# Will this change to a Trainium2 kernel pass its check?

The kernel runs 3 model parts in a row (gemma270, modernb, openelm) on the 8 cores of one Trainium2 chip. It is written with Tile and Bass and kept as a source tree under src/, which a build step joins into one file. The check builds it, runs it in the instruction-level simulator with the race detector on, and compares the outputs with a reference. The source before the change passes.

## The change

~~~diff
--- a/src/common/consts.py
+++ b/src/common/consts.py
@@ -37,6 +37,9 @@
 def where(core):
     table = core.nc.inline_tensor(row_positions(), name="row_positions")
     core.nc.gpsimd.dma_start(out=core.tile("where")[:], in_=tokens.own(core, table[:, :, :], core.pool_pid))
+def mine_load(core):
+    table = core.nc.inline_tensor(np.repeat(np.eye(CORES, dtype=np.float32)[:, None, :], P, axis=1), name="mine")
+    return core.tile("mine"), [((slice(0, P),), tokens.own(core, table[:, :, :]))]
 def table_load(core):
     table = core.nc.inline_tensor(np.concatenate([rotation(), owners()], axis=1), name="tables")
     return core.tile("tables"), [((slice(0, P),), table[:, :])]
--- /dev/null
+++ b/src/common/to_first.py
@@ -0,0 +1,22 @@
+from concourse import mybir
+from concourse.libnrt import CoreAddress, get_dma_mask_from_physical
+from concourse.replica_groups import logical_to_physical_core_id
+from src.common.hw import ALL_CORES, CORES
+NODE = 128
+def route(rank, first):
+    here, there = (logical_to_physical_core_id(x) for x in (first + rank, first))
+    return CoreAddress.from_physical(there), get_dma_mask_from_physical(here, there)
+def to_first(core, whole, place, src, then=None):
+    tc = core.tc
+    with tc.collective(replica_groups=ALL_CORES, shared_outs=[whole[:]], sems=1) as cc:
+        for arm in tc.SwitchCoreId([mybir.EngineType.Pool], n=NODE):
+            rank = arm.logical % CORES
+            first = arm.logical - rank
+            to, engines = route(rank, first)
+            cc.remote_dma(place(rank), src, remote_sem=cc.sems[0], pid=to.pnc, routing_id=to.rid, dma_engine_mask=engines)
+            if rank == 0:
+                total = sum(route(r, first)[1].bit_count() for r in range(CORES))
+                cc.wait_inc(cc.sems[0], total, acquire=[whole[:]])
+                if then:
+                    then()
+
--- a/src/gemma270/output.py
+++ b/src/gemma270/output.py
@@ -1,6 +1,6 @@
 from src.common.arena import view
-from src.common.exchange import Exchange
 from src.common.hw import BF16
+from src.common.to_first import to_first
 from src.gemma270.config import DIM_TILES
 def finish(core, g):
     core.nc.vector.tensor_copy(core.tile("g.y")[:, :, g.cols], core.tile("g.x" + g.tag)[:])
@@ -13,15 +13,9 @@
         for k in range(DIM_TILES):
             nc.tensor.transpose(ps[0:n, k, :], part[:, k, s, :], core.tile("ident")[:])
         nc.vector.tensor_copy(rows[:, s, :], ps[0:n].rearrange("p k f -> p (k f)"))
-    gather(core, "y0" + g.tag, rows[:].rearrange("p s f -> p (s f)"), [n, 1280])
-def gather(core, name, rows, shape):
-    whole = core.nc.dram_tensor(f"gather_{name}", [8, *shape], BF16)
-    core.gathered[name] = whole
-    ex = Exchange(core, [whole], 1)
-    ex.gather(whole[:, :, :], rows, "R p f -> S R p f", whole)
-    ex.close()
-def store(core, g):
-    out = core.outs[0][:, :].rearrange("(i r s) f -> r i (s f)", r=8, s=2)
-    part = out[:, g.first // 2 : (g.first + g.size) // 2, :]
-    core.nc.sync.dma_start(out=part, in_=core.gathered["y0" + g.tag][:, :, :])
+    whole = nc.dram_tensor("y0" + g.tag, [8 * g.size, 640], BF16)
+    place = whole[:, :].rearrange("(i r s) f -> r i (s f)", r=8, s=2)
+    out = core.outs[0][8 * g.first : 8 * (g.first + g.size), :]
+    store = lambda: nc.gpsimd.dma_start(out=out, in_=whole[:, :])
+    to_first(core, whole, lambda r: place[r], rows[:].rearrange("p s f -> p (s f)"), store)
 
--- a/src/modernb/output.py
+++ b/src/modernb/output.py
@@ -1,6 +1,6 @@
 from src.common.arena import view
 from src.common.hw import BF16
-from src.gemma270.output import gather
+from src.common.to_first import to_first
 from src.modernb.config import DIM_TILES, TOKENS
 def send(core):
     nc, y, rows = core.nc, core.tile("m.y"), core.tile("m.y_rows")
@@ -8,8 +8,8 @@
     for k in range(DIM_TILES):
         nc.tensor.transpose(ps[0:TOKENS, k, :], y[:, k, :], core.tile("ident")[:])
     nc.vector.tensor_copy(rows[:], ps[0:TOKENS].rearrange("p k f -> p (k f)"))
-    gather(core, "y1", rows[:], [TOKENS, 768])
-def store(core):
-    out = core.outs[1][:, :].rearrange("(i r) f -> r i f", r=8)
-    core.nc.sync.dma_start(out=out, in_=core.gathered["y1"][:, :, :])
+    whole = nc.dram_tensor("y1", [8 * TOKENS, 768], BF16)
+    place = whole[:, :].rearrange("(i r) f -> r i f", r=8)
+    store = lambda: nc.gpsimd.dma_start(out=core.outs[1][:, :], in_=whole[:, :])
+    to_first(core, whole, lambda r: place[r], rows[:], store)
 
--- a/src/openelm/ffn.py
+++ b/src/openelm/ffn.py
@@ -1,13 +1,13 @@
 from src.common.arena import view
-from src.common.exchange import Exchange
 from src.common.hw import ACT, ALU, BF16, P
 from src.common.matmul import chain, cols
+from src.common.to_first import to_first
 from src.openelm.config import ALL_SEQS, DIM_TILES, HIDDEN, SEQS
 def ffn(core):
     nc, w = core.nc, core.stream
     h = core.tile("o.h2_all")[:].rearrange("p r (k c) -> p k r c", c=SEQS)
     hid, part, parts = core.tile("o.hid"), core.tile("o.part"), core.tile("o.parts")
-    ex = Exchange(core, [parts], 1)
+    nc.gpsimd.memset(parts[:], 0.0)
     first = 0
     for f, m in enumerate(HIDDEN):
         ps = view(core.arena.bank((4, 5, 6, 0)[f], [2 * ALL_SEQS]), 2, ALL_SEQS)
@@ -20,7 +20,6 @@
     ps = view(core.arena.bank(3, [DIM_TILES * ALL_SEQS]), DIM_TILES, ALL_SEQS)
     for o in range(DIM_TILES):
         chain(core, ps[:, o, :], [(w["o.w_down"][0:m, f, cols(o)], hid[0:m, f, :]) for f, m in enumerate(HIDDEN)])
-    nc.vector.tensor_copy(part[:], ps.rearrange("p o n -> p (o n)"))
-    ex.gather(parts[:], part[:], "R p f -> S p R f", parts)
-    ex.close()
+    nc.vector.tensor_tensor(part[:], ps.rearrange("p o n -> p (o n)"), core.tile("o.x2_own")[:], ALU.add)
+    to_first(core, parts, lambda r: parts[:, r, :], part[:])
 
--- a/src/openelm/output.py
+++ b/src/openelm/output.py
@@ -1,6 +1,6 @@
 from src.common import transpose
 from src.common.arena import view
-from src.common.hw import ALU, BF16
+from src.common.hw import BF16
 from src.common.matmul import chain
 from src.openelm.config import ALL_SEQS, DIM_TILES, SEQS
 def finish(core):
@@ -8,11 +8,9 @@
     parts, y, rows = core.tile("o.parts"), core.tile("o.y"), core.tile("o.y_rows")
     total = core.arena.bank(0, [288])
     chain(core, total[:, 0:288], [(core.tile("ident")[:], parts[:, r, :]) for r in range(8)])
-    x2 = core.tile("o.x2_all")[:].rearrange("p r (k c) -> p k r c", c=SEQS)
     got = total[:, 0:288].rearrange("p (k r c) -> p k r c", k=DIM_TILES, r=8)
     out = y[:].rearrange("p k (c r) -> p k r c", r=8)
-    for c in range(SEQS):
-        nc.vector.tensor_tensor(out[:, :, :, c], got[:, :, :, c], x2[:, :, :, c], ALU.add)
+    nc.vector.tensor_copy(out, got)
     for half in range(2):
         ps = view(core.arena.bank(1 + half, [768], BF16), 6, 128)
         for k in range(6):
--- a/src/openelm/plan.py
+++ b/src/openelm/plan.py
@@ -19,7 +19,7 @@
         Buf("o.mix_y", [4, SEQS], BF16, "o.att", "o.out", parts=64),
         Buf("o.x2", [DIM_TILES * SEQS], F32, "o.out", "o.ffn"),
         Buf("o.h2", [DIM_TILES * SEQS], BF16, "o.out", "o.ffn"),
-        Buf("o.x2_all", [8, DIM_TILES * SEQS], F32, "o.out", "end"),
+        Buf("o.x2_own", [DIM_TILES * ALL_SEQS], F32, "o.out", "o.ffn"),
         Buf("o.h2_all", [8, DIM_TILES * SEQS], BF16, "o.out", "o.ffn"),
         Buf("o.hid", [4, ALL_SEQS], BF16, "o.ffn", "o.ffn"),
         Buf("o.part", [DIM_TILES * ALL_SEQS], BF16, "o.ffn", "end"),
--- a/src/openelm/project.py
+++ b/src/openelm/project.py
@@ -10,8 +10,8 @@
     shape = [P, DIM_TILES, SEQS]
     full = lambda t: t[:].rearrange("p (k c) -> p k c", c=SEQS)
     x2, h2 = full(core.tile("o.x2")), full(core.tile("o.h2"))
-    alls = core.tile("o.h2_all"), core.tile("o.x2_all")
-    ex = Exchange(core, alls, 2)
+    whole = core.tile("o.h2_all")
+    ex = Exchange(core, [whole], 1)
     ps = view(core.arena.bank(1, [36]), DIM_TILES, SEQS)
     for o in range(DIM_TILES):
         pairs = [(w["o.w_ox"][:, g, cols(o)], mx[:, g, :]) for g in range(4)]
@@ -24,7 +24,9 @@
     t = core.tmp("o_scaled2", shape, F32)
     nc.vector.tensor_tensor(t[:], x2, r[:].unsqueeze(1).to_broadcast(shape), ALU.mult)
     nc.vector.tensor_tensor(h2, t[:], core.tile("gains")[:, G_M : G_M + 12].unsqueeze(2).to_broadcast(shape), ALU.mult)
-    for whole, name in zip(alls, ("o.h2", "o.x2")):
-        ex.gather(whole[:], core.tile(name)[:], "R p f -> S p R f", whole)
+    ex.gather(whole[:], core.tile("o.h2")[:], "R p f -> S p R f", whole)
     ex.close()
+    own = core.tile("mine")[:].unsqueeze(1).unsqueeze(3).to_broadcast([P, DIM_TILES, 8, SEQS])
+    spread = x2.unsqueeze(2).to_broadcast([P, DIM_TILES, 8, SEQS])
+    nc.vector.tensor_tensor(core.tile("o.x2_own")[:].rearrange("p (k r c) -> p k r c", k=DIM_TILES, r=8), spread, own, ALU.mult)
 
--- a/src/schedule.py
+++ b/src/schedule.py
@@ -22,6 +22,7 @@
         Buf("head_ones", [128], BF16, "load", "end"),
         Buf("turn", [128], BF16, "late", "end"),
         Buf("owner", [4], BF16, "late", "end"),
+        Buf("mine", [8], F32, "load", "end"),
         Buf("where", [2], F32, "load", "late"),
         Buf("eps", [8], F32, "load", "end"),
     ]
@@ -49,7 +50,7 @@
     g_load.turns_to_columns(core)
 def late_loads(core):
     rows = g_config.late_gains(core.ins) + m_config.gain_rows(core.ins) + o_config.gain_rows(core.ins)
-    return [(core.tile("gain_rows2"), consts.gain_pieces(18, rows)), m_load.loads(core), consts.table_load(core)]
+    return [(core.tile("gain_rows2"), consts.gain_pieces(18, rows)), m_load.loads(core), consts.table_load(core), consts.mine_load(core)]
 def late_gains(core):
     consts.gain_columns(core, core.tile("gain_rows2"), 18, 88)
     root = 640.0**0.5
@@ -112,7 +113,6 @@
         g_output.send(core, A, (4, 5))
     ffn.add()
     g_output.finish(core, B)
-    g_output.store(core, A)
 def run(tc, stack, ins, outs):
     arena = Arena(tc, stack, buffers(), STAGES)
     scratch = stack.enter_context(tc.sbuf_pool(name="scratch", bufs=2))
@@ -139,8 +139,6 @@
     o_qkv.place(core)
     o_attend.attend(core)
     o_project.project_out(core)
-    g_output.store(core, B)
-    m_output.store(core)
     o_ffn.ffn(core)
     o_output.finish(core)
 
~~~

## Review

The diff replaces Exchange by a new to_first built on tc.collective, cc.remote_dma and cc.wait_inc, and it drops three store calls in src/schedule.py. Starting from these names in the diff: where does the source before the change use Exchange, collective, remote_dma, wait_inc, SwitchCoreId and gathered, and which of these lines belong to code that the change keeps?

~~~text
$ grep -rnE 'Exchange|collective|remote_dma|wait_inc|SwitchCoreId|gathered|x2_all|pool_pid|ALL_CORES|def own|dma_start|indirect' src
src/modernb/output.py:14:    core.nc.sync.dma_start(out=out, in_=core.gathered["y1"][:, :, :])
src/modernb/qkv.py:2:from src.common.exchange import Exchange
src/modernb/qkv.py:32:    ex = Exchange(core, [keys, vals], 2)
src/schedule.py:41:        core.nc.scalar.dma_start(out=gains[place], in_=src)
src/common/tokens.py:2:def own(core, ap, pid=None):
src/common/core.py:7:        self.pool_pid = tc.nc.gpsimd.partition_id()
src/common/core.py:8:        self.gathered = {}
src/common/stream.py:21:                nc.sync.dma_start(out=dst, in_=src).then_inc(sem, 16)
src/common/consts.py:13:def owners():
src/common/consts.py:39:    core.nc.gpsimd.dma_start(out=core.tile("where")[:], in_=tokens.own(core, table[:, :, :], core.pool_pid))
src/common/exchange.py:2:from src.common.hw import ALL_CORES
src/common/exchange.py:3:class Exchange:
src/common/exchange.py:6:        self.cc = self.stack.enter_context(core.tc.collective(replica_groups=ALL_CORES, shared_outs=[o[:] for o in outs], sems=sems))
src/common/exchange.py:11:        inc = self.cc.remote_dma_broadcast_einops(dst, src, remote_sem=sem, repeat=pattern, sizes=sizes or None)
src/common/exchange.py:12:        self.cc.wait_inc(sem, inc, acquire=[whole[:]])
src/common/hw.py:6:ALL_CORES = [list(range(CORES))]
src/gemma270/output.py:2:from src.common.exchange import Exchange
src/gemma270/output.py:19:    core.gathered[name] = whole
src/gemma270/output.py:20:    ex = Exchange(core, [whole], 1)
src/gemma270/output.py:26:    core.nc.sync.dma_start(out=part, in_=core.gathered["y0" + g.tag][:, :, :])
src/gemma270/qkv.py:3:from src.common.exchange import Exchange
src/gemma270/qkv.py:16:    return Exchange(core, [core.tile(f"g{i}.{t}{g.tag}") for g in GROUPS for t in ("keys", "vals")], 4)
src/openelm/output.py:11:    x2 = core.tile("o.x2_all")[:].rearrange("p r (k c) -> p k r c", c=SEQS)
src/openelm/output.py:21:    nc.sync.dma_start(out=core.outs[2][:, :], in_=rows[:])
src/openelm/project.py:3:from src.common.exchange import Exchange
src/openelm/project.py:13:    alls = core.tile("o.h2_all"), core.tile("o.x2_all")
src/openelm/project.py:14:    ex = Exchange(core, alls, 2)
src/openelm/plan.py:22:        Buf("o.x2_all", [8, DIM_TILES * SEQS], F32, "o.out", "end"),
src/openelm/ffn.py:2:from src.common.exchange import Exchange
src/openelm/ffn.py:10:    ex = Exchange(core, [parts], 1)
~~~

The grep searched the whole of src: remote_dma_broadcast_einops and wait_inc stand in src/common/exchange.py lines 11 and 12, SwitchCoreId stands nowhere, and core.gathered is read in the two store functions the diff removes. Following Exchange to its definition: how does every core of the group send, increment and wait in the version before the change, and which scope encloses these steps?

~~~text
$ cat -n src/common/exchange.py | sed -n '1,20p'
1	from contextlib import ExitStack
2	from src.common.hw import ALL_CORES
3	class Exchange:
4	    def __init__(self, core, outs, sems):
5	        self.stack = ExitStack()
6	        self.cc = self.stack.enter_context(core.tc.collective(replica_groups=ALL_CORES, shared_outs=[o[:] for o in outs], sems=sems))
7	        self.slot = 0
8	    def gather(self, dst, src, pattern, whole, **sizes):
9	        sem = self.cc.sems[self.slot]
10	        self.slot += 1
11	        inc = self.cc.remote_dma_broadcast_einops(dst, src, remote_sem=sem, repeat=pattern, sizes=sizes or None)
12	        self.cc.wait_inc(sem, inc, acquire=[whole[:]])
13	        return self.cc.last_trigger
14	    def close(self):
15	        self.stack.close()
~~~

The new function to_first in the diff rests on calls of the libraries that the first grep did not find in src: cc.remote_dma, tc.SwitchCoreId, CoreAddress.from_physical and get_dma_mask_from_physical. Where in lib/concourse are these and wait_inc defined?

~~~text
$ grep -rnE 'def (collective|remote_dma\w*|wait_inc|SwitchCoreId|from_physical|get_dma_mask_from_physical|logical_to_physical_core_id|_?Collective\w*)|class \w*(Collective|CoreAddress|SwitchCore)\w*|shared_outs' lib/concourse
(library or docs, not printed)
~~~

The exchange lines showed each core broadcasting and calling wait_inc in one scope. The grep of lib/concourse pointed to tile.py lines 603 to 981 for TileCollectiveContext and its wait_inc. Following cc.wait_inc and shared_outs of the diff into tile.py: what does the scope emit at its entry and exit, and how does wait_inc turn its count into a semaphore wait?

~~~text
$ cat -n lib/concourse/tile.py | sed -n '690,769p'
(library or docs, not printed)
~~~

Lines 737 to 769 of tile.py do not show what the scope emits at entry or exit; they show that wait_inc announces a count, that arms of a core switch may differ, and that the join pads the other arms to the largest count. The diff sums bit_count of masks for that count. Where in tile.py are remote_dma, the mask, the padding and the switch handled?

~~~text
$ grep -rnE 'def (remote_\w+|__getattr__|_send\w*|_remote\w*|Switch\w*|_?pad\w*|_check_\w*|collective\w*|signal\w*|nonuniform\w*)|remote_dma\(|dma_engine_mask|bit_count|not a declared|raise .*[Ss]witch' lib/concourse/tile.py
(library or docs, not printed)
~~~

The grep pointed to tile.py lines 1108 to 1141 for the definition of remote_dma with its dma_engine_mask and to 2266 and 2623 for the scope and the core switch; no line of it shows padding. Following cc.remote_dma of the diff: which arguments are required, what is said of the count that one send adds and of a destination in the sender's own core?

~~~text
$ cat -n lib/concourse/tile.py | sed -n '1106,1168p'
(library or docs, not printed)
~~~

Lines 1127 to 1139 of tile.py showed that a send takes one destination, touches the slot and asks for the entry barrier wait through _entry_barrier_wait_once; line 1156 gives one count per mask engine for the fused form, and a self-send was not settled for remote_dma. The diff removes store calls and adds mine_load in src/schedule.py: what order do sends and stores have there?

~~~text
$ cat -n src/schedule.py | sed -n '70,145p'
70	    g_qkv.tables(core, 0, "q")
71	    with behind(core, matmul), as_written(core, "PE"):
72	        _, turned = g_qkv.queries(core, 0, A)
73	        last = g_qkv.queries(core, 0, B)
74	    with behind(core, turned, sent):
75	        g_load.mask(core)
76	    with behind(core, *last, sent):
77	        late_gains(core)
78	    first = first_layer(core)
79	    with behind(core, first.last, first.product):
80	        late_tables(core)
81	    second_layer(core, first)
82	def first_layer(core):
83	    g_attend.attend(core, 0, A)
84	    g_project.project_out(core, 0, A)
85	    ffn = Ffn(core, 0, A).run(0, 8)
86	    with behind(core, ffn.last):
87	        g_attend.attend(core, 0, B)
88	    ffn.run(8, 16)
89	    g_project.project_out(core, 0, B)
90	    ffn.add()
91	    core.ex = g_qkv.exchange(core, 1)
92	    g_qkv.tables(core, 1)
93	    g_qkv.keys_values(core, 1, A, core.ex)
94	    g_qkv.queries(core, 1, A)
95	    return Ffn(core, 0, B).run(0, 16)
96	def second_layer(core, before):
97	    before.add()
98	    with behind(core, before.last):
99	        g_attend.attend(core, 1, A)
100	    g_qkv.keys_values(core, 1, B, core.ex)
101	    core.ex.close()
102	    g_project.project_out(core, 1, A)
103	    g_qkv.queries(core, 1, B)
104	    ffn = Ffn(core, 1, A).run(0, 16)
105	    with behind(core, ffn.last):
106	        g_attend.attend(core, 1, B)
107	    ffn.add()
108	    g_output.finish(core, A)
109	    g_project.project_out(core, 1, B)
110	    ffn = Ffn(core, 1, B).run(0, 16)
111	    with behind(core, ffn.product):
112	        g_output.send(core, A, (4, 5))
113	    ffn.add()
114	    g_output.finish(core, B)
115	    g_output.store(core, A)
116	def run(tc, stack, ins, outs):
117	    arena = Arena(tc, stack, buffers(), STAGES)
118	    scratch = stack.enter_context(tc.sbuf_pool(name="scratch", bufs=2))
119	    core = core_module.Core(tc, ins, outs, arena, scratch)
120	    core.stream = Stream(core)
121	    begin(core)
122	    gemma(core)
123	    weights = o_plan.weights(core.ins)
124	    last = m_qkv.qkv(core)
125	    with behind(core, *last):
126	        for n in range(5):
127	            o_cache.key_columns(core, n)
128	    core.stream.hold(core.tile("m.keys"), core.tile("m.vals"))
129	    core.stream.run([*o_plan.cache(core)[1:], *weights])
130	    m_attend.attend(core)
131	    g_output.send(core, B, (0, 1))
132	    m_project.project_out(core)
133	    m_ffn.ffn(core)
134	    o_cache.value_rows(core)
135	    o_qkv.take(core)
136	    o_qkv.qkv(core)
137	    m_output.send(core)
138	    core.nc.gpsimd.memset(core.tile("o.q")[:], 0.0)
139	    o_qkv.place(core)
140	    o_attend.attend(core)
141	    o_project.project_out(core)
142	    g_output.store(core, B)
143	    m_output.store(core)
144	    o_ffn.ffn(core)
145	    o_output.finish(core)
~~~

Lines 111 to 143 of src/schedule.py showed send for A inside a behind block, send for B before m_project.project_out, the dropped store for A at line 115, ahead of the send for B, and the other two dropped stores at lines 142 and 143; late_loads is not in them. The diff adds mine_load to late_loads, a Buf and DRAM names "y0" + g.tag and y1. Which lines of src use late_loads, pids, stream steps, output names and the lifetimes of these tiles?

~~~text
$ grep -rnE 'late_loads|late_tables|pid|STAGES|"o\.(parts|part|x2|y|y_rows|h2)"|"m\.(y|y_rows)"|"g\.(y|rows|y_rows|x)|"y[0-9]|dram_tensor|ExternalOutput|then_inc|wait_ge|def (hold|run|own|behind|as_written|tile|late\w*|settle|alloc\w*)|^TOKENS|^SEQS|^ALL_SEQS|^NODE|tables' src
src/main.py:10:def tile_stack_gemma270_modernb_openelm_kernel(tc, ins, outs):
src/modernb/config.py:1:TOKENS = 64
src/modernb/output.py:6:    nc, y, rows = core.nc, core.tile("m.y"), core.tile("m.y_rows")
src/modernb/output.py:11:    gather(core, "y1", rows[:], [TOKENS, 768])
src/modernb/output.py:14:    core.nc.sync.dma_start(out=out, in_=core.gathered["y1"][:, :, :])
src/modernb/plan.py:27:        Buf("m.y", [DIM_TILES, n], BF16, "m.ffn", "end"),
src/modernb/plan.py:28:        Buf("m.y_rows", [768], BF16, "m.ffn", "end", parts=n),
src/modernb/ffn.py:18:    nc.vector.tensor_tensor(core.tile("m.y")[:], core.tile("m.x1")[:], ps, ALU.add)
src/modernb/qkv.py:9:    y = core.tile("g.y")[:].rearrange("p k (i s) -> p k i s", s=2)[:, :, 0:TOKENS, 1]
src/schedule.py:11:STAGES = ["load"] + g_plan.STAGES[:10] + ["late"] + g_plan.STAGES[10:]
src/schedule.py:12:STAGES += ["o.cache", "m.qkv", "m.att", "m.out", "m.ffn", "o.qkv", "o.att", "o.out", "o.ffn", "end"]
src/schedule.py:15:        Buf("tables", [132], F32, "load", "late"),
src/schedule.py:44:    core.stream.run([x, weights[0], turn, *weights[1:4], *late_loads(core)])
src/schedule.py:50:def late_loads(core):
src/schedule.py:53:def late_gains(core):
src/schedule.py:57:def late_tables(core):
src/schedule.py:58:    consts.unpack_tables(core)
src/schedule.py:64:    g_qkv.tables(core, 0, "k")
src/schedule.py:70:    g_qkv.tables(core, 0, "q")
src/schedule.py:80:        late_tables(core)
src/schedule.py:92:    g_qkv.tables(core, 1)
src/schedule.py:116:def run(tc, stack, ins, outs):
src/schedule.py:117:    arena = Arena(tc, stack, buffers(), STAGES)
src/common/tokens.py:2:def own(core, ap, pid=None):
src/common/tokens.py:3:    pid = core.pid if pid is None else pid
src/common/tokens.py:7:    cut = ap[(bass.ds(pid, 1), *[slice(None)] * len(names))]
src/common/arena.py:41:    def tile(self, name):
src/common/core.py:6:        self.pid = tc.nc.sync.partition_id()
src/common/core.py:7:        self.pool_pid = tc.nc.gpsimd.partition_id()
src/common/core.py:12:    def tile(self, name):
src/common/stream.py:21:                nc.sync.dma_start(out=dst, in_=src).then_inc(sem, 16)
src/common/stream.py:26:    def run(self, loads):
src/common/stream.py:30:    def hold(self, *tiles):
src/common/order.py:9:def as_written(core, *engines):
src/common/order.py:13:def behind(core, *earlier):
src/common/consts.py:13:def owners():
src/common/consts.py:39:    core.nc.gpsimd.dma_start(out=core.tile("where")[:], in_=tokens.own(core, table[:, :, :], core.pool_pid))
src/common/consts.py:41:    table = core.nc.inline_tensor(np.concatenate([rotation(), owners()], axis=1), name="tables")
src/common/consts.py:42:    return core.tile("tables"), [((slice(0, P),), table[:, :])]
src/common/consts.py:43:def unpack_tables(core):
(77 lines in all)
~~~

No printed line shows whose outputs are compared; that stays open. Before the change each exchange announced arrivals on every core; now seven ranks announce none in to_first. Following TileCollectiveContext, which the grep of lib/concourse placed at tile.py line 603: what keeps a fast core's next entry signal from meeting a slow core's barrier wait?

~~~text
$ cat -n lib/concourse/tile.py | sed -n '603,682p'
(library or docs, not printed)
~~~

Lines 618 to 627 of tile.py showed that collectives which follow one another on one set of groups, in the unnamed stream and with one setting of alternate_barrier_sems, have a token and barrier semaphores in common (two sets in turn with that keyword, and not those that an entry keeps), so that a core's next ready signal cannot come ahead of its own receives. In to_first seven ranks receive nothing. Following tc.collective, placed at tile.py line 2266 by the earlier grep: what is the default of alternate_barrier_sems, and what does it say of collectives whose members do not all receive?

~~~text
$ cat -n lib/concourse/tile.py | sed -n '2266,2345p'
(library or docs, not printed)
~~~

Line 2275 of tile.py gives alternate_barrier_sems the default False, and neither Exchange nor to_first sets it; lines 2280 to 2283 say nothing on members that do not all receive, and 2339 to 2345 point on to the barrier of _collective_alloc. Reading on from there: does the text demand that each member wait for arrivals before the next collective?

~~~text
$ cat -n lib/concourse/tile.py | sed -n '2345,2424p'
(library or docs, not printed)
~~~

Lines 2363 to 2367 of tile.py bear on it: alternate_barrier_sems is to be True where a body's transfers do not tie all cores of a replica group to one another, so that no signal counts for a barrier before its own, and to_first does not pass it. Following the race detector that lib/concourse/race_detector.pyi names: which text says how increments of a semaphore that meet a wait are judged?

~~~text
$ grep -rnE '[Ss]emaphore race|SemaphoreRace|semaphore_race|sem_race|unordered (inc|sem)|racing (inc|sem)|ambiguous' lib/concourse
(library or docs, not printed)
~~~

The grep shows that SemaphoreRace is a class of its own under RaceCondition (race_detector.pyi line 42), though not how increments are judged. Open: whose outputs are compared, the stream count for mine, the self-send mask and the arms of the core switch. Which of these hazards does the check on the changed kernel report?

## Verdict

1. The change replaces all-to-all gathers by to_first: eight ranks send to rank 0, and wait_inc stands in rank 0's arm alone. The x2 gather becomes a masked local add.
2. Before: Exchange.gather (exchange.py lines 11-12) announced the arrivals of the whole broadcast on each core. By tile.py lines 618-624 its next ready signal followed its own receives, so it followed each peer's pass through the entry barrier.
3. Now: seven ranks receive nothing. After the send a rank can issue its next ready signal while a slower core still awaits another rank's signal for the current barrier. Both raise the same barrier semaphore.
4. Next collectives on ALL_CORES exist: send for A (schedule.py line 112) precedes m_qkv (line 124, Exchange in modernb/qkv.py line 32), and m_output.send (137) precedes project_out (141, project.py line 14).
5. tile.py lines 2363-2367 ask for alternate_barrier_sems=True where a body's transfers do not tie all cores of a replica group to one another; its default is False (2275) and to_first leaves it so. The wait can therefore be met by different increments. This weighs most and likely fires as SemaphoreRace.
6. Count: lines 1156-1157 give one per mask engine for the fused form; for remote_dma the summed bit_count likely agrees, not closed.
7. Open, weighed lower: comparison of other cores' outputs, the mine load's stream semaphore, arm handling in SwitchCoreId, the memset of o.parts before the ready signal, BF16 rounding of x2.

Forecast: semaphore race.

## The check

~~~text
tile_stack_gemma270_modernb_openelm.py: 43 modules, 1442 lines
E   concourse.bass_interp.WorkerRaceCondition: Worker process crashed during simulation: 1 (exit code 1), 5 (exit code 1)
E   Worker 1 raised bass_rust.SemaphoreRace: core 1 (I-3198) increments semaphore 255:monotonic_255 from 48 to 50 and is ordered neither after Pool (I-3009)'s wait for it >= 48 nor after core 0 (I-3002) (incremented it to 34), core 6 (I-3002) (incremented it to 36), core 1 (I-3002) (incremented it to 38), core 3 (I-3002) (incremented it to 40), core 5 (I-3002) (incremented it to 42), core 7 (I-3002) (incremented it to 44), core 2 (I-3002) (incremented it to 46), core 4 (I-3002) (incremented it to 48), which that wait counted: on hardware it may land first and be what that wait saw instead.
E   (The other workers' errors are in this exception's `raised`, and on stderr.)
1 failed
~~~

## Finding the cause

The run answered with a SemaphoreRace: core 1 raises monotonic_255 from 48 to 50 in I-3198, unordered after the Pool wait I-3009 for 48, which counts increments of I-3002. Following those names into check.log: do other workers report anything else?

~~~text
$ grep -rnE 'SemaphoreRace|RaceCondition|I-3002|I-3009|I-3198|to_first|output.py|project.py|exchange.py|qkv.py|ffn.py|schedule.py|Error' check.log
35:bass_rust.SemaphoreRace: core 1 (I-3198) increments semaphore 255:monotonic_255 from 48 to 50 and is ordered neither after Pool (I-3009)'s wait for it >= 48 nor after core 0 (I-3002) (incremented it to 34), core 6 (I-3002) (incremented it to 36), core 1 (I-3002) (incremented it to 38), core 3 (I-3002) (incremented i
51:bass_rust.SemaphoreRace: core 1 (I-3198) increments semaphore 255:monotonic_255 from 50 to 52 and is ordered neither after Pool (I-3007)'s wait for it >= 48 nor after core 0 (I-3002) (incremented it to 34), core 6 (I-3002) (incremented it to 36), core 1 (I-3002) (incremented it to 38), core 3 (I-3002) (incremented i
65:E   concourse.bass_interp.WorkerRaceCondition: Worker process crashed during simulation: 1 (exit code 1), 5 (exit code 1)
66:E   Worker 1 raised bass_rust.SemaphoreRace: core 1 (I-3198) increments semaphore 255:monotonic_255 from 48 to 50 and is ordered neither after Pool (I-3009)'s wait for it >= 48 nor after core 0 (I-3002) (incremented it to 34), core 6 (I-3002) (incremented it to 36), core 1 (I-3002) (incremented it to 38), core 3 (I-
~~~

The diff's to_first shares barrier semaphores with Exchange by default, and tile.py lines 2363 to 2367 ask for alternate_barrier_sems where a body does not tie all cores. Following that keyword: how do the libraries key the semaphores of such collectives?

~~~text
$ grep -rnE 'alternate_barrier_sems|_alternate_barrier_turns' lib/concourse
(library or docs, not printed)
~~~

check.log lines 35 and 51 give a SemaphoreRace, each on core 1's increment I-3198 (48 to 50 against the wait I-3009, 50 to 52 against the wait I-3007). The grep of lib/concourse led back to tile.py line 2417; by lines 2417 to 2421, read before the verdict, the keyword picks one of two barrier sets in turn. Does the race vanish when to_first takes its two sets in turn, and is any other fault left?

The message names monotonic_255: core 1's I-3198 raises it from 48 to 50, unordered after Pool's wait I-3009 for 48 and after the eight increments I-3002 that the wait counted. This is likely the entry barrier that to_first and the next collective share, because tc.collective in to_first.py leaves alternate_barrier_sems at its default False (tile.py line 2275). Only rank 0 announces arrivals there, so the other seven ranks have no arrivals of this collective to wait for, and core 1 can issue the next ready signal while a peer still waits in the current barrier. Exchange.gather announced the broadcast's arrivals on each core, and by tile.py lines 618 to 624 the next ready signal followed them. tile.py lines 2363 to 2367 ask for the keyword in such bodies.

~~~diff
--- a/src/common/to_first.py
+++ b/src/common/to_first.py
@@ -8,7 +8,7 @@
     return CoreAddress.from_physical(there), get_dma_mask_from_physical(here, there)
 def to_first(core, whole, place, src, then=None):
     tc = core.tc
-    with tc.collective(replica_groups=ALL_CORES, shared_outs=[whole[:]], sems=1) as cc:
+    with tc.collective(replica_groups=ALL_CORES, shared_outs=[whole[:]], sems=1, alternate_barrier_sems=True) as cc:
         for arm in tc.SwitchCoreId([mybir.EngineType.Pool], n=NODE):
             rank = arm.logical % CORES
             first = arm.logical - rank
~~~

The check likely passes: to_first then has its own two barrier sets in turn, so a fast core's next signal cannot count for the barrier that a slow core still waits on. The comparison of outputs is the part least certain, because no printed line shows which cores' outputs it reads.

~~~text
tile_stack_gemma270_modernb_openelm.py: 43 modules, 1442 lines
Relative error of output 0 in the simulator: 5.274e-03
Relative error of output 1 in the simulator: 6.055e-03
Relative error of output 2 in the simulator: 6.589e-03
1 passed
~~~

## Why

In src/common/to_first.py eight ranks send to rank 0 and wait_inc stands in rank 0's arm alone, so the other seven announce no arrivals; Exchange.gather announced them on each core. The changed kernel failed with SemaphoreRace: core 1's I-3198 raised monotonic_255 from 48 to 50, ordered neither after Pool's wait I-3009 for 48 nor after the eight increments I-3002 it counted. Adding only alternate_barrier_sems=True to the collective in to_first.py let the check pass. This fits a barrier semaphore on which a later collective's ready signal could count for an earlier wait; no printed line ties monotonic_255 or these instructions to a particular collective. In these runs the check passed without the keyword while each collective announced arrivals on every core, failed once to_first announced them on rank 0 alone, and passed with the keyword on to_first.

Read before the verdict: src/common/exchange.py:1-20, lib/concourse/tile.py:690-769, lib/concourse/tile.py:1106-1168, src/schedule.py:70-145, lib/concourse/tile.py:603-682, lib/concourse/tile.py:2266-2345, lib/concourse/tile.py:2345-2424.
